# Will this change to a Trainium2 kernel pass its check?

The kernel runs 3 model parts in a row (sana, mpt1b, qwenmoe) on the 8 cores of one Trainium2 chip. It is written with Tile and Bass and kept as a source tree under src/, which a build step joins into one file. The check builds it, runs it in the instruction-level simulator with the race detector on, and compares the outputs with a reference. The source before the change passes.

## The change

~~~diff
--- a/src/common/consts.py
+++ b/src/common/consts.py
@@ -15,18 +15,19 @@
     "eps": ("keep", 832, (P, 4), F32),
     "vecs": ("keep", 864, (ROWS, P), BF),
     "smask": ("keep", 1120, (P, 132), BF),
+    "delta": ("keep", 17504, (P, 16, 16), BF),
+    "pick": ("keep", 18016, (P, 16), BF),
+    "tables": ("work", 27808, (P, 532), F32),
 }
 EPS = (1e-5, 1e-6, -0.5)
 def tables(k):
-    heads = np.arange(P) // 32
-    same = heads[:, None] == heads[None, :]
-    mask = np.concatenate([same, heads[:, None] == np.arange(4)[None, :]], axis=1)
-    k.table["eye"] = k.nc.inline_tensor(np.eye(P, dtype=np.float32), name="eye")
-    k.table["smask"] = k.nc.inline_tensor(mask.astype(np.float32), name="smask")
+    heads, one = np.arange(P) // 32, np.eye(16)
+    same = np.concatenate([heads[:, None] == heads[None, :], heads[:, None] == np.arange(4)[None, :]], axis=1)
+    columns = [np.eye(P), same, np.tile(one.reshape(1, -1), (P, 1)), np.tile(one, (8, 1))]
+    k.table["tables"] = k.nc.inline_tensor(np.concatenate(columns, axis=1).astype(np.float32), name="tables")
 def load(k):
     nc, b = k.nc, k.buf
-    nc.gpsimd.dma_start(out=b["ident"][:], in_=k.table["eye"][:, :]).then_inc(k.sem("ident"), 16)
-    nc.gpsimd.dma_start(out=b["smask"][:], in_=k.table["smask"][:, :]).then_inc(k.sem("smask"), 16)
+    nc.scalar.dma_start(out=b["tables"][:], in_=k.table["tables"][:, :]).then_inc(k.sem("tables"), 16)
     nc.vector.memset(b["vecs"][:], 0.0).then_inc(k.sem("const"), 1)
     nc.vector.memset(b["ones"][:], 1.0).then_inc(k.sem("const"), 1)
     for i, e in enumerate(EPS):
@@ -40,9 +41,17 @@
             parts.append((b["vecs"][row + whole : row + whole + 1, 0 : length % P], source[whole * P : length].unsqueeze(0)))
         for out, in_ in parts:
             nc.scalar.dma_start(out=out, in_=in_).then_inc(k.sem("vecs"), 16)
+def cast_tables(k):
+    nc, b = k.nc, k.buf
+    nc.vector.wait_ge(k.sem("tables"), 16)
+    at = 0
+    for name, width in (("ident", P), ("smask", 132), ("delta", 256), ("pick", 16)):
+        out = b[name][:].rearrange("p a c -> p (a c)") if name == "delta" else b[name][:]
+        nc.vector.tensor_copy(out, b["tables"][:, at : at + width]).then_inc(k.sem("cast"), 1)
+        at += width
 def turn_vectors(k):
     nc, b = k.nc, k.buf
-    nc.tensor.wait_ge(k.sem("ident"), 16)
+    nc.tensor.wait_ge(k.sem("cast"), 1)
     nc.tensor.wait_ge(k.sem("vecs"), 16 * VECTOR_PARTS)
     bank = k.bank[SIDE][:].bitcast(BF)
     flip(nc, bank, [b["vecs"][:, :]], b["ident"]).then_inc(k.full[SIDE], 1)
--- a/src/common/pe.py
+++ b/src/common/pe.py
@@ -7,4 +7,7 @@
         rows, w = block.shape[0], block.shape[1]
         last = nc.tensor.transpose(bank[0:w, j * pitch : j * pitch + rows], block, ident[0:rows, 0:rows])
     return last
+def warm(k, n):
+    for _ in range(n):
+        k.nc.tensor.matmul(k.bank[7][:, 0:128], k.buf["ident"][:], k.buf["ident"][:], start=True, stop=True)
 
--- a/src/common/section.py
+++ b/src/common/section.py
@@ -6,12 +6,14 @@
             self.used = (*self.used, name)
         return super().__getitem__(name)
 @contextmanager
-def section(k, name):
+def section(k, name, apart=()):
     end = k.sem("done." + name)
     k.buf.used = ()
     done = {(end, 1): []}
     with k.tc.tile_critical(name=name, done=done):
         yield
         k.nc.gpsimd.nop().then_inc(end, 1)
-        done[(end, 1)] += [k.buf[n][:] for n in k.buf.used]
+        done[(end, 1)] += [k.buf[n][:] for n in k.buf.used if n not in apart]
+        for n in apart:
+            done[(k.sem("done." + n), 1)] = [k.buf[n][:]]
 
--- a/src/mpt1b/ln_in.py
+++ b/src/mpt1b/ln_in.py
@@ -6,10 +6,9 @@
 OTHER = ((range(0, 5), True), (range(5, 10), True), (range(10, 16), False))
 NORM = ln_rows.RowNorm("mln", 512, 0, LN_IN, (FIRST, OTHER, OTHER), DIM, G_A, None)
 def _rows(k, i):
-    return k.buf["y0"][:, i + 1].rearrange("p r c -> p (r c)")[:, 0:DIM]
+    return k.buf[f"y0_{i + 1}"][:].rearrange("p r c -> p (r c)")[:, 0:DIM]
 def keep_residual(k, i):
-    rows = k.buf["y0"][:, i + 1].rearrange("p r c -> p (r c)")
-    k.nc.sync.wait_ge(arrival(k, "y0", i + 1), 16)
+    rows = k.buf[f"y0_{i + 1}"][:].rearrange("p r c -> p (r c)")
     k.nc.sync.dma_start(out=k.buf["m.res"][:, i, :], in_=rows[:, bass.ds(k.core * COLS, COLS)]).then_inc(k.sem(f"m.res{i}"), 16)
 def measure(k, i):
     k.nc.vector.wait_ge(arrival(k, "y0", i + 1), 16)
@@ -21,4 +20,8 @@
     ln_rows.normalize(k, NORM, i, _rows(k, i), k.buf["m.z"][:, i % 2, :])
 def turn(k, i):
     ln_rows.turn(k, NORM, i, k.buf["m.z"][:, i % 2, :], k.buf["m.h"][:, i])
+def wait_read(k, engine):
+    engine.wait_ge(k.sem("mln_z"), 3)
+    for i in range(3):
+        engine.wait_ge(k.sem(f"m.res{i}"), 16)
 
--- a/src/qwenmoe/attend.py
+++ b/src/qwenmoe/attend.py
@@ -10,10 +10,9 @@
     nc.tensor.wait_ge(k.free[4 + m % 3], m // 3)
     blocks = [b["q.qb"][:, HEAD * h : HEAD * (h + 1)] for h in range(2)]
     flip(nc, bank, blocks, b["ident"], pitch=TOKENS).then_inc(k.full[4 + m % 3], 1)
-    nc.vector.wait_ge(k.sem("delta"), 16)
     nc.vector.wait_ge(k.full[4 + m % 3], m // 3 + 1)
     queries = bank[:, 0:32].rearrange("p (h b) -> p h b", h=2).unsqueeze(3).to_broadcast([P, 2, TOKENS, TOKENS])
-    own = b["q.delta"][:].unsqueeze(1).to_broadcast([P, 2, TOKENS, TOKENS])
+    own = b["delta"][:].unsqueeze(1).to_broadcast([P, 2, TOKENS, TOKENS])
     nc.vector.tensor_tensor(b["q.qm"][:], queries, own, op=ALU.mult).then_inc(k.free[4 + m % 3], 1)
 def score(k):
     nc, b, v, m = k.nc, k.buf, k.sem("att_v"), F_QUERY
@@ -60,7 +59,7 @@
     flip(nc, bank, blocks, b["ident"], pitch=TOKENS).then_inc(k.full[4 + m % 3], 1)
     nc.vector.wait_ge(k.full[4 + m % 3], m // 3 + 1)
     probs = bank[:, 0:64].rearrange("p (g b) -> p g b", g=4).unsqueeze(3).to_broadcast([P, 4, TOKENS, TOKENS])
-    own = b["q.delta"][:].unsqueeze(1).to_broadcast([P, 4, TOKENS, TOKENS])
+    own = b["delta"][:].unsqueeze(1).to_broadcast([P, 4, TOKENS, TOKENS])
     nc.vector.tensor_tensor(b["q.pm"][:], probs, own, op=ALU.mult).then_inc(k.free[4 + m % 3], 1)
 def mix(k):
     nc, b, m, n = k.nc, k.buf, F_PROBS, MIX
--- a/src/qwenmoe/keys.py
+++ b/src/qwenmoe/keys.py
@@ -1,16 +1,7 @@
-import numpy as np
 from src.common.kit import BF, P
 from src.common.pe import flip
 from src.common.stream import filled
-from src.qwenmoe.config import KEYS, TOKENS
-def table(k):
-    one = np.eye(TOKENS, dtype=np.float32)
-    k.table["delta"] = k.nc.inline_tensor(one.reshape(1, -1), name="delta")
-    k.table["pick"] = k.nc.inline_tensor(np.tile(one, (8, 1)), name="pick")
-def load(k):
-    source = k.table["delta"][:, :].to_broadcast([P, TOKENS * TOKENS])
-    k.nc.gpsimd.dma_start(out=k.buf["q.delta"][:].rearrange("p b m -> p (b m)"), in_=source).then_inc(k.sem("delta"), 16)
-    k.nc.gpsimd.dma_start(out=k.buf["q.pick"][:], in_=k.table["pick"][:, :]).then_inc(k.sem("pick"), 16)
+from src.qwenmoe.config import KEYS
 def turn(k, g):
     nc = k.nc
     m, slot = KEYS[g], f"q.K{g // 4}"
--- a/src/qwenmoe/plan.py
+++ b/src/qwenmoe/plan.py
@@ -1,7 +1,7 @@
 from src.common.kit import BF, F32, P
 from src.common.stream import TAIL, narrow
 from src.mpt1b import config as mpt
-from src.qwenmoe.config import CHUNKS, COLS, EXTRA, PAST, QK, ROWS, TOKENS
+from src.qwenmoe.config import CHUNKS, COLS, EXTRA, PAST, QK, ROWS, TOKENS, V
 from src.sana import config as sana
 CORE = ("core_a", "core_b", "hbm")
 SHARDS = {
@@ -10,8 +10,6 @@
     "qwenmoe_k_past": (None, CORE, None, None), "qwenmoe_v_past": (None, CORE, None, None),
 }
 EARLY_BUFFERS = {
-    "q.delta": ("keep", 17504, (P, TOKENS, TOKENS), BF),
-    "q.pick": ("keep", 18016, (P, TOKENS), BF),
     "q.xr": ("ring", TAIL, (TOKENS, 8, COLS), BF),
     "q.xs": ("ring", TAIL + 4096, (ROWS, COLS), BF),
 }
@@ -60,9 +58,9 @@
 def loads(k):
     i, square = k.ins, (CHUNKS, COLS)
     keys = _cache_loads(k, "k", (narrow(0), narrow(1)), (sana.KV + 6, sana.KV + 7))
-    places = {"q": (narrow(10), mpt.V[2]), "k": (narrow(11), mpt.OUT[2]), "v": (("work", 0), mpt.ATTEND[2] + 1)}
+    places = {"q": (("c", 0), None), "k": (("c", 8192), None), "v": (narrow(10), mpt.V[2])}
     first = [(f"q.w{n}", at, square, _chunks(i[f"qwenmoe_w_{n}"][:, :]), after) for n, (at, after) in places.items()]
-    values = _cache_loads(k, "v", (("c", 0), ("c", 8192)), (None, None))
-    last = [("q.wo", narrow(10), square, _chunks(i["qwenmoe_w_o"][:, :]), QK)]
+    values = _cache_loads(k, "v", (("c", 0), ("c", 8192)), (QK, QK))
+    last = [("q.wo", narrow(10), square, _chunks(i["qwenmoe_w_o"][:, :]), V)]
     return keys, first, values + last
 
--- a/src/qwenmoe/rows.py
+++ b/src/qwenmoe/rows.py
@@ -12,7 +12,6 @@
     gather_tokens(k, k.buf["q.parts"][:], k.buf["m.part"][1:ROWS:2, 0, :], arrival(k, "qpart", 0))
 def add_up(k):
     nc, b = k.nc, k.buf
-    nc.tensor.wait_ge(k.sem("pick"), 16)
     nc.tensor.wait_ge(arrival(k, "qx", 0), 16)
     nc.tensor.wait_ge(arrival(k, "qpart", 0), 16)
     residual = b["q.xr"][:].rearrange("t r c -> t (r c)")
@@ -20,7 +19,7 @@
         n, cols = SUM + c, slice(512 * c, 512 * (c + 1))
         acc = k.bank[n % 4][0:TOKENS, :]
         nc.tensor.wait_ge(k.free[n % 4], n // 4)
-        nc.tensor.matmul(acc, b["q.pick"][:], b["q.parts"][:, cols], start=True, stop=False)
+        nc.tensor.matmul(acc, b["pick"][:], b["q.parts"][:, cols], start=True, stop=False)
         nc.tensor.matmul(acc, b["ident"][0:TOKENS, 0:TOKENS], residual[:, cols], start=False, stop=True).then_inc(k.full[n % 4], 1)
         engine, copy = (nc.scalar, nc.scalar.copy) if c % 2 else (nc.vector, nc.vector.tensor_copy)
         engine.wait_ge(k.full[n % 4], n // 4 + 1)
--- a/src/sana/down.py
+++ b/src/sana/down.py
@@ -11,5 +11,9 @@
     nc.vector.wait_ge(k.full[n % 4], n // 4 + 1)
     nc.vector.tensor_tensor(b["ys"][:, t, :], acc, b["x1"][:, t, :], op=ALU.add).then_inc(k.free[n % 4], 1)
     nc.gpsimd.wait_ge(k.free[n % 4], n // 4 + 1)
-    gather_rows(k, b["y0"][:, t], b["ys"][:, t, :], arrival(k, "y0", t))
+    gather_rows(k, b[f"y0_{t}"][:], b["ys"][:, t, :], arrival(k, "y0", t))
+def gathered(k):
+    for t in DOWN_ORDER:
+        k.nc.sync.wait_ge(arrival(k, "y0", t), 16)
+        k.nc.sync.nop().then_inc(k.sem(f"done.y0_{t}"), 1)
 
--- a/src/sana/ln_in.py
+++ b/src/sana/ln_in.py
@@ -6,8 +6,8 @@
 OTHER = ((range(0, 5), True), (range(5, 10), True), (range(10, 18), False))
 NORM = ln_rows.RowNorm("ln", 448, 0, LN_IN, (FIRST, OTHER, OTHER, OTHER), DIM, G_A, B_A)
 def load(k, t):
-    rows = k.ins["sana_x"][t * P : (t + 1) * P, :]
-    k.nc.sync.dma_start(out=k.buf["x"][:, t, :], in_=rows).then_inc(k.sem(f"x{t}"), 16)
+    queue, rows = k.nc.sync if t >= 2 else k.nc.scalar, k.ins["sana_x"][t * P : (t + 1) * P, :]
+    queue.dma_start(out=k.buf["x"][:, t, :], in_=rows).then_inc(k.sem(f"x{t}"), 16)
 def measure(k, t):
     k.nc.vector.wait_ge(k.sem(f"x{t}"), 16)
     ln_rows.measure(k, NORM, t, k.buf["x"][:, t, :])
--- a/src/sana/mix.py
+++ b/src/sana/mix.py
@@ -1,5 +1,6 @@
 from src.common.arena import SIDE
-from src.common.kit import ALU, BF, P
+from src.common.exchange import arrival
+from src.common.kit import ALU, P
 from src.common.outbox import post, turn_out
 from src.sana.config import F_MIX, F_QUERY, GROUPS, MIX, STATE
 def attend(k, t):
@@ -36,4 +37,7 @@
     nc.scalar.copy(b["mixR"][:, t, :], bank[0:32, 256:384]).then_inc(k.free[4 + m % 3], 1)
     nc.gpsimd.wait_ge(k.free[4 + m % 3], m // 3 + 1)
     post(k, b["mixT"], b["mixO"], b["mixR"], "mix", t)
+def wait_gathered(k, engine):
+    for t in range(4):
+        engine.wait_ge(arrival(k, "mix", t), 32)
 
--- a/src/sana/plan.py
+++ b/src/sana/plan.py
@@ -13,7 +13,7 @@
     "mixT": ("b", 0, (P, TILES, CHUNKS, P), BF),
     "h2T": ("a", 0, (P, TILES, CHUNKS, P), BF),
     "hidT": ("b", 0, (P, TILES, CHUNKS, P), BF),
-    "y0": ("c", 0, (P, TILES, 8, COLS), BF),
+    **{f"y0_{t}": ("c", 4480 * t, (P, 8, COLS), BF) for t in range(TILES)},
     "brow": ("keep", 1408, (1, BROW), BF),
     "xres": ("keep", 4832, (P, TILES, COLS), BF),
     "x1": ("keep", 7072, (P, TILES, COLS), F32),
--- a/src/sana/state.py
+++ b/src/sana/state.py
@@ -15,7 +15,7 @@
                 rhs = b["vt"][:, t, cols] if right is None else right
                 last = nc.tensor.matmul(out, b["kt"][:, t, cols], rhs, start=t == 0, stop=t == TILES - 1)
     last.then_inc(k.full[SIDE], 1)
-    nc.vector.wait_ge(k.sem("smask"), 16)
+    nc.vector.wait_ge(k.sem("cast"), 4)
     nc.vector.wait_ge(k.full[SIDE], STATE + 1)
     for g, w in GROUPS:
         state, ksum = bank[0:w, 129 * g : 129 * g + w], bank[0:w, 129 * g + 128 : 129 * g + 129]
--- a/src/sana/up.py
+++ b/src/sana/up.py
@@ -26,4 +26,7 @@
     nc.vector.tensor_copy(b["hidR"][0:24, t, :], bank[0:24, 256:384]).then_inc(k.free[4 + m % 3], 1)
     nc.gpsimd.wait_ge(k.free[4 + m % 3], m // 3 + 1)
     post(k, b["hidT"], b["hidO"], b["hidR"], "hid", t)
+def wait_input(k, engine):
+    for t in range(4):
+        engine.wait_ge(arrival(k, "h2", t), 32)
 
--- a/src/schedule.py
+++ b/src/schedule.py
@@ -1,5 +1,5 @@
 from contextlib import ExitStack
-from src.common import acts, consts, exchange, stream
+from src.common import acts, consts, exchange, pe, stream
 from src.common.arena import open_arena, place
 from src.common.kit import Kit, P
 from src.common.section import section
@@ -27,27 +27,35 @@
         open_arena(stack, k)
         consts.tables(k)
         alibi.table(k)
-        keys.table(k)
         for buffers in (consts.BUFFERS, plan.BUFFERS, m_plan.BUFFERS, m_plan.MLP_BUFFERS, q_plan.EARLY_BUFFERS, q_plan.BUFFERS):
             place(k, buffers)
         first = plan.loads(k)
         m_first, m_ups, m_downs = m_plan.loads(k)
         q_keys, q_first, q_last = q_plan.loads(k)
         stream.place_loads(k, [*first, *m_first, *q_keys, *m_ups, *m_downs, *q_first, *q_last])
-        with section(k, "rows"):
+        tiles = [f"y0_{t}" for t in range(4)]
+        with section(k, "sana", apart=tiles):
             sana_loads(k, [*first, *m_first])
             sana_attention(k)
+            mix.wait_gathered(k, k.nc.sync)
+            stream.issue(k, q_keys[0:1])
             sana_mlp(k)
+            up.wait_input(k, k.nc.sync)
+            stream.issue(k, q_keys[1:2])
+            down.gathered(k)
+        for t in (1, 2, 3, 0):
+            store_rows(k, 0, t, k.buf[tiles[t]])
+        with section(k, "mpt"):
             for i in range(3):
                 m_ln_in.keep_residual(k, i)
-            stream.issue(k, [*q_keys, *m_ups, *m_downs[0:2]])
+            stream.issue(k, [*m_ups, *m_downs[0:2]])
+            m_ln_in.wait_read(k, k.nc.sync)
+            stream.issue(k, q_first[0:2])
             mpt_attention(k)
             m_up.wait_input(k, k.nc.sync)
-            stream.issue(k, [*m_downs[2:4], *q_first])
+            stream.issue(k, [*m_downs[2:4], *q_first[2:3]])
         with section(k, "mlp"):
             mpt_mlp(k)
-        for t in range(4):
-            store_rows(k, 0, t, k.buf["y0"][:, t])
         with section(k, "tokens"):
             qwen_scores(k, q_last)
         store_rows(k, 1, 0, k.buf["m.y1_0"])
@@ -62,26 +70,28 @@
     ln_in.load(k, 1)
     k.core = k.nc.sync.partition_id()
     k.head0 = plan.first_column(k.nc.sync, k.core)
-    stream.issue(k, loads[0:2])
+    stream.issue(k, loads[0:1])
     project.load_head_rows(k)
-    ln_in.load(k, 2)
-    ln_in.load(k, 3)
+    stream.issue(k, loads[1:2])
+    consts.load(k)
+    for t in (2, 3):
+        ln_in.load(k, t)
     stream.issue(k, loads[2:3])
     out.load(k)
     stream.issue(k, loads[3:])
-    consts.load(k)
     project.load_column_rows(k)
     alibi.load(k)
-    keys.load(k)
 def sana_attention(k):
     acts.use(k, acts.LOG_EXP)
     state.clear(k)
     ln_mid.clear(k)
     up.clear(k)
     ln_in.measure(k, 0)
+    consts.cast_tables(k)
     ln_in.normalize(k, 0)
     ln_in.measure(k, 1)
     consts.turn_vectors(k)
+    pe.warm(k, 40)
     ln_in.turn(k, 0)
     for t in range(4):
         project.keys(k, t)
@@ -145,11 +155,12 @@
     m_ln_in.turn(k, 0)
     for i in range(3):
         qkv.keys(k, i)
+        if i < 2:
+            m_ln_in.measure(k, i + 1)
+            m_ln_in.normalize(k, i + 1)
         if i:
             attend.score(k, i - 1)
         if i < 2:
-            m_ln_in.measure(k, i + 1)
-            m_ln_in.normalize(k, i + 1)
             m_ln_in.turn(k, i + 1)
         else:
             attend.mix(k, 0)
@@ -177,8 +188,6 @@
         keys.turn(k, g)
     for m in keys.KEYS[5:]:
         k.nc.gpsimd.wait_ge(k.free[4 + m % 3], m // 3 + 1)
-    for t in range(4):
-        k.nc.gpsimd.wait_ge(exchange.arrival(k, "y0", t), 16)
 def mpt_mlp(k):
     acts.use(k, acts.GELU)
     q_project.load(k)
~~~

## Review

Nothing has been read yet apart from the diff, which moves tables, loads, stores and waits. This look asks what src/schedule.py runs and in which order.

~~~text
$ cat -n src/schedule.py | sed -n '81,160p'
81	    ln_in.measure(k, 0)
82	    ln_in.normalize(k, 0)
83	    ln_in.measure(k, 1)
84	    consts.turn_vectors(k)
85	    ln_in.turn(k, 0)
86	    for t in range(4):
87	        project.keys(k, t)
88	        if t < 3:
89	            ln_in.normalize(k, t + 1)
90	            ln_in.turn(k, t + 1)
91	        if t < 2:
92	            ln_in.measure(k, t + 2)
93	        project.values(k, t)
94	    k.nc.gpsimd.wait_ge(k.sem("door"), 16)
95	    project.query(k, 0)
96	    state.gather(k)
97	    project.query(k, 1)
98	    project.turn_query(k, 0)
99	    mix.attend(k, 0)
100	    project.query(k, 2)
101	    mix.turn(k, 0)
102	    project.turn_query(k, 1)
103	    mix.attend(k, 1)
104	    project.query(k, 3)
105	    mix.turn(k, 1)
106	    project.turn_query(k, 2)
107	    mix.attend(k, 2)
108	    project.turn_query(k, 3)
109	    mix.turn(k, 2)
110	    mix.attend(k, 3)
111	    mix.turn(k, 3)
112	    alibi.make(k)
113	def sana_mlp(k):
114	    acts.use(k, acts.GELU)
115	    out.step(k, 0)
116	    out.step(k, 1)
117	    ln_mid.root(k, 0)
118	    out.step(k, 2)
119	    ln_mid.normalize(k, 0)
120	    ln_mid.turn(k, 0)
121	    ln_mid.root(k, 1)
122	    out.step(k, 3)
123	    ln_mid.normalize(k, 1)
124	    ln_mid.turn(k, 1)
125	    ln_mid.root(k, 2)
126	    up.step(k, 0)
127	    ln_mid.normalize(k, 2)
128	    ln_mid.turn(k, 2)
129	    ln_mid.root(k, 3)
130	    up.step(k, 1)
131	    up.turn(k, 0)
132	    ln_mid.normalize(k, 3)
133	    ln_mid.turn(k, 3)
134	    up.step(k, 2)
135	    up.turn(k, 1)
136	    up.step(k, 3)
137	    up.turn(k, 2)
138	    up.turn(k, 3)
139	    acts.use(k, acts.LOG_EXP)
140	    for i in range(4):
141	        down.step(k, i)
142	def mpt_attention(k):
143	    m_ln_in.measure(k, 0)
144	    m_ln_in.normalize(k, 0)
145	    m_ln_in.turn(k, 0)
146	    for i in range(3):
147	        qkv.keys(k, i)
148	        if i:
149	            attend.score(k, i - 1)
150	        if i < 2:
151	            m_ln_in.measure(k, i + 1)
152	            m_ln_in.normalize(k, i + 1)
153	            m_ln_in.turn(k, i + 1)
154	        else:
155	            attend.mix(k, 0)
156	        qkv.values(k, i)
157	        qkv.turn(k, i)
158	    attend.mix(k, 1)
159	    attend.score(k, 2)
160	    m_out.step(k, 0)
~~~

The lines of src/schedule.py showed the order of the steps, not memory areas. This look asks how arena.py turns an area name and an offset into SBUF bytes.

~~~text
$ cat -n src/common/arena.py | sed -n '1,80p'
1	from concourse import mybir
2	from src.common.kit import F32, P
3	BASE = 16_512
4	REGIONS = {"ring": 103_680, "a": 18_432, "b": 18_432, "c": 17_920, "keep": 18_432, "work": 35_904}
5	ACC, FLIP, SIDE = (0, 1, 2, 3), (4, 5, 6), 7
6	def start_of(region):
7	    names = list(REGIONS)
8	    return BASE + sum(REGIONS[n] for n in names[: names.index(region)])
9	def open_arena(stack, k):
10	    nc = k.nc
11	    assert nc.sbuf_base <= BASE, nc.sbuf_base
12	    slab = nc.sbuf_tensor("arena", [P, BASE + sum(REGIONS.values()) - nc.sbuf_base], mybir.dt.uint8)
13	    stack.enter_context(slab)
14	    for b in range(8):
15	        k.buf[f"bank{b}"] = stack.enter_context(nc.psum_tensor(f"bank{b}", [P, 512], F32))
16	    k.full = [k.sem(f"full{b}") for b in range(8)]
17	    k.free = [k.sem(f"free{b}") for b in range(8)]
18	def place(k, buffers):
19	    for name, (region, offset, shape, dtype) in buffers.items():
20	        size = dtype_size(dtype)
21	        for n in shape[1:]:
22	            size *= n
23	        assert offset % 32 == 0 and offset + size <= REGIONS[region], (name, offset, size)
24	        k.buf[name] = k.nc.alloc_sbuf_tensor_at(name, list(shape), dtype, offset=start_of(region) + offset)
25	def dtype_size(dtype):
26	    return 4 if dtype == F32 else 2
~~~

The lines of src/schedule.py did not show the MPT placements. This look asks which buffers, loads and after values src/mpt1b/plan.py sets.

~~~text
$ cat -n src/mpt1b/plan.py | sed -n '1,80p'
1	from src.common.kit import BF, F32, P
2	from src.common.stream import narrow
3	from src.mpt1b.config import CHUNKS, COLS, DIM, MID, QK, TILES
4	from src.sana import config as sana
5	CORE = ("core_a", "core_b", "hbm")
6	SHARDS = {
7	    "mpt1b_w_q": (None, CORE), "mpt1b_w_k": (None, CORE), "mpt1b_w_v": (None, CORE), "mpt1b_w_o": (None, CORE),
8	    "mpt1b_g_m": (CORE,), "mpt1b_w_up": (None, CORE), "mpt1b_w_down": (CORE, None), "mpt1b_slope": (CORE,),
9	}
10	BUFFERS = {
11	    "m.h": ("a", 0, (P, TILES, CHUNKS, P), BF),
12	    "m.mixT": ("b", 4608, (P, TILES, CHUNKS, P), BF),
13	    "m.h2T": ("a", 0, (P, TILES, CHUNKS, P), BF),
14	    "m.res": ("keep", 4832, (P, TILES, COLS), BF),
15	    "m.x1": ("keep", 7072, (P, TILES, COLS), F32),
16	    "m.alibi": ("keep", 13120, (P, 2, 384), F32),
17	    "m.slope": ("keep", 16192, (P, 2), BF),
18	    "m.neg": ("keep", 17472, (P, 2), F32),
19	    "mmidst": ("keep", 16224, (P, TILES, 1, 6), F32),
20	    "mmidgot": ("keep", 16320, (P, TILES, 8, 6), F32),
21	    "mlnst": ("keep", 16896, (P, TILES, 4, 6), F32),
22	    "mlnmv": ("keep", 17184, (P, TILES, 2), F32),
23	    "mlntmp": ("keep", 17216, (P, TILES), F32),
24	    "mlnr": ("keep", 17248, (P, TILES), F32),
25	    "mmidmv": ("keep", 17280, (P, TILES, 2), F32),
26	    "mmidtmp": ("keep", 17312, (P, TILES), F32),
27	    "mmidr": ("keep", 17344, (P, TILES), F32),
28	    "m.max": ("keep", 17376, (P, 6), F32),
29	    "m.sum": ("keep", 17408, (P, 6), F32),
30	    "m.inv": ("keep", 17440, (P, 6), F32),
31	    "m.qkT": ("work", 0, (P, 4, TILES * P), BF),
32	    "m.v": ("work", 3072, (P, TILES, COLS), BF),
33	    "m.s": ("work", 4608, (P, 2, 384), F32),
34	    "m.p": ("work", 7680, (P, 2, 384), BF),
35	    "m.pT": ("work", 9216, (P, 2, 384), BF),
36	    "m.mixO": ("work", 10976, (P, TILES, COLS), BF),
37	    "m.zs": ("work", 14048, (P, 2, COLS), BF),
38	    "m.h2O": ("work", 15200, (P, TILES, COLS), BF),
39	    "m.z": ("work", 24736, (P, 2, DIM), BF),
40	    "m.gap": ("work", 24736, (P, 2, 384), F32),
41	    "m.qk": ("work", 32928, (P, 2, 512), BF),
42	}
43	MLP_BUFFERS = {
44	    "m.part": ("b", 0, (P, TILES, DIM), BF),
45	    "m.got": ("work", 24736, (P, 2, 8, COLS), BF),
46	    "m.y1_0": ("a", 0, (P, 8, COLS), BF),
47	    "m.y1_1": ("a", 4096, (P, 8, COLS), BF),
48	    "m.ys": ("work", 12512, (P, TILES, COLS), BF),
49	    "m.hid": ("work", 32928, (P, 2, 512), BF),
50	    "m.hidT": ("work", 16736, (P, TILES, 8, P), BF),
51	    "m.y1_2": ("a", 8192, (P, 8, COLS), BF),
52	}
53	def _chunks(source):
54	    return lambda slot: [(slot[:, :, :], source.rearrange("(c p) n -> p c n", p=P))]
55	def loads(k):
56	    i, square, w = k.ins, (CHUNKS, COLS), k.ins["mpt1b_w_up"]
57	    first = [(f"m.w{n}", narrow(8 + j), square, _chunks(i[f"mpt1b_w_{n}"][:, :]), None) for j, n in enumerate("qkvo")]
58	    free = (sana.QUERY + 3, sana.OUT + 3, sana.OUT + 3, sana.UP + 3)
59	    up = [(f"m.up{j}", narrow(2 + j), (4, MID), _chunks(w[512 * j : 512 * (j + 1), :]), free[j]) for j in range(4)]
60	    w = i["mpt1b_w_down"]
61	    free = (sana.DOWN + 3, sana.DOWN + 3, QK[2], QK[2])
62	    down = [(f"m.down{j}", narrow(6 + j), (2, DIM), _chunks(w[COLS * j : COLS * (j + 1), :]), free[j]) for j in range(4)]
63	    return first, up, down
~~~

The lines of src/schedule.py did not show the Qwen placements. This look asks which buffers, loads and after values src/qwenmoe/plan.py sets before the change.

~~~text
$ cat -n src/qwenmoe/plan.py | sed -n '1,70p'
1	from src.common.kit import BF, F32, P
2	from src.common.stream import TAIL, narrow
3	from src.mpt1b import config as mpt
4	from src.qwenmoe.config import CHUNKS, COLS, EXTRA, PAST, QK, ROWS, TOKENS
5	from src.sana import config as sana
6	CORE = ("core_a", "core_b", "hbm")
7	SHARDS = {
8	    "qwenmoe_w_q": (None, CORE), "qwenmoe_w_k": (None, CORE), "qwenmoe_w_v": (None, CORE), "qwenmoe_w_o": (None, CORE),
9	    "qwenmoe_b_q": (CORE,), "qwenmoe_b_k": (CORE,), "qwenmoe_b_v": (CORE,),
10	    "qwenmoe_k_past": (None, CORE, None, None), "qwenmoe_v_past": (None, CORE, None, None),
11	}
12	EARLY_BUFFERS = {
13	    "q.delta": ("keep", 17504, (P, TOKENS, TOKENS), BF),
14	    "q.pick": ("keep", 18016, (P, TOKENS), BF),
15	    "q.xr": ("ring", TAIL, (TOKENS, 8, COLS), BF),
16	    "q.xs": ("ring", TAIL + 4096, (ROWS, COLS), BF),
17	}
18	BUFFERS = {
19	    "q.parts": ("b", 12288, (P, 2048), BF),
20	    "q.rows": ("work", 8192, (TOKENS, 2048), BF),
21	    "q.sq": ("ring", TAIL, (TOKENS, 2048), BF),
22	    "q.h": ("ring", TAIL + 4608, (P, CHUNKS, TOKENS), BF),
23	    "q.qk": ("keep", 1408, (TOKENS, 4, 2, 64), F32),
24	    "q.v": ("keep", 3456, (TOKENS, COLS), F32),
25	    "q.c": ("keep", 4832, (TOKENS, 4, 2, 64), F32),
26	    "q.s": ("work", 10240, (TOKENS, 4, 2, 64), F32),
27	    "q.rot": ("work", 8192, (TOKENS, 4, 2, 64), F32),
28	    "q.qb": ("keep", 11552, (TOKENS, COLS), BF),
29	    "q.qm": ("work", 22880, (P, 2, TOKENS, TOKENS), BF),
30	    "q.sc": ("a", 12288, (TOKENS, 2, EXTRA), F32),
31	    "q.p": ("a", 14368, (TOKENS, 2, EXTRA), F32),
32	    "q.pb": ("a", 16448, (TOKENS, 2, PAST), BF),
33	    "q.res": ("keep", 12064, (TOKENS, COLS), BF),
34	    "q.ss": ("keep", 12576, (TOKENS, 1), F32),
35	    "q.ms": ("keep", 12608, (TOKENS, 1), F32),
36	    "q.root": ("keep", 12640, (TOKENS, 1), F32),
37	    "q.top": ("keep", 12672, (TOKENS, 2), F32),
38	    "q.sum": ("keep", 12704, (TOKENS, 2), F32),
39	    "q.inv": ("keep", 12736, (TOKENS, 2), F32),
40	    "q.pn": ("keep", 12768, (TOKENS, 2), F32),
41	    "q.bias": ("b", 16384, (TOKENS, 3 * COLS), BF),
42	    "q.cos": ("b", 17920, (TOKENS, 64), BF),
43	    "q.sin": ("b", 18048, (TOKENS, 64), BF),
44	    "q.prod": ("keep", 15168, (TOKENS, 2, 128), F32),
45	    "q.pm": ("work", 0, (P, 4, TOKENS, TOKENS), BF),
46	    "q.mx": ("work", 2048, (TOKENS, COLS), BF),
47	    "q.mixO": ("work", 2560, (P, 32), BF),
48	    "q.ys": ("work", 3136, (TOKENS, COLS), BF),
49	    "q.y2": ("work", 3648, (TOKENS, 8, COLS), BF),
50	    "q.mixT": ("keep", 10144, (P, 8, 32), BF),
51	}
52	def _chunks(source):
53	    return lambda slot: [(slot[:, :, :], source.rearrange("(c p) n -> p c n", p=P))]
54	def _cache(source):
55	    return lambda slot: [(slot[:, :, :], source.rearrange("b h (p s) e -> p (b h) (s e)", p=P))]
56	def _cache_loads(k, which, places, after):
57	    past = k.ins[f"qwenmoe_{which}_past"]
58	    name = which.upper()
59	    return [(f"q.{name}{j}", places[j], (16, 256), _cache(past[8 * j : 8 * j + 8]), after[j]) for j in range(2)]
60	def loads(k):
61	    i, square = k.ins, (CHUNKS, COLS)
62	    keys = _cache_loads(k, "k", (narrow(0), narrow(1)), (sana.KV + 6, sana.KV + 7))
63	    places = {"q": (narrow(10), mpt.V[2]), "k": (narrow(11), mpt.OUT[2]), "v": (("work", 0), mpt.ATTEND[2] + 1)}
64	    first = [(f"q.w{n}", at, square, _chunks(i[f"qwenmoe_w_{n}"][:, :]), after) for n, (at, after) in places.items()]
65	    values = _cache_loads(k, "v", (("c", 0), ("c", 8192)), (None, None))
66	    last = [("q.wo", narrow(10), square, _chunks(i["qwenmoe_w_o"][:, :]), QK)]
67	    return keys, first, values + last
~~~

The plans use job numbers by name without their values. This look asks for the values of the step numbers.

~~~text
$ grep -rnE '^[A-Z_0-9, ]+ ?= ' src
src/mpt1b/ln_mid.py:4:NORM = ln_cols.ColumnNorm("mmid", COLS, F_MID, (128, 128), G_M, None)
src/mpt1b/config.py:1:TILES = 3
src/mpt1b/config.py:2:DIM = 2048
src/mpt1b/config.py:3:CHUNKS = 16
src/mpt1b/config.py:4:COLS = 256
src/mpt1b/config.py:5:HEAD = 128
src/mpt1b/config.py:6:SCALE = 0.088388348
src/mpt1b/config.py:7:MID = 1024
src/mpt1b/config.py:8:QK, V, SCORE, ATTEND, OUT = (28, 30, 34), (29, 33, 39), (31, 35, 42), (37, 40, 45), (44, 47, 48)
src/mpt1b/config.py:9:UP = ((49, 50), (55, 62), (68, 71))
src/mpt1b/config.py:10:DOWN = ((51, 52, 53, 54), (63, 66, 67, 70), (72, 73, 75, 76))
src/mpt1b/config.py:11:LN_IN, PROBS, F_MID, F_UP = 28, 37, (43, 48, 49), ((54, 55), (56, 59), (62, 63))
src/mpt1b/config.py:12:TURN, REDUCE, SIDE_END = 2, 5, 8
src/mpt1b/config.py:13:G_A, G_M = 42, 58
src/mpt1b/plan.py:5:CORE = ("core_a", "core_b", "hbm")
src/mpt1b/plan.py:6:SHARDS = {
src/mpt1b/plan.py:10:BUFFERS = {
src/mpt1b/plan.py:43:MLP_BUFFERS = {
src/mpt1b/ln_in.py:5:FIRST = ((range(0, 5), False), (range(5, 10), True), (range(10, 16), False))
src/mpt1b/ln_in.py:6:OTHER = ((range(0, 5), True), (range(5, 10), True), (range(10, 16), False))
src/mpt1b/ln_in.py:7:NORM = ln_rows.RowNorm("mln", 512, 0, LN_IN, (FIRST, OTHER, OTHER), DIM, G_A, None)
src/qwenmoe/config.py:1:TOKENS = 16
src/qwenmoe/config.py:2:DIM = 2048
src/qwenmoe/config.py:3:CHUNKS = 16
src/qwenmoe/config.py:4:COLS = 256
src/qwenmoe/config.py:5:HEAD = 128
src/qwenmoe/config.py:6:PAST = 256
src/qwenmoe/config.py:7:SCALE = 0.088388348
src/qwenmoe/config.py:8:ROWS = 32
src/qwenmoe/config.py:9:SUM, QK, V, SCORE, MIX, OUT, ACC_END = 56, 60, 61, 64, 69, 74, 77
src/qwenmoe/config.py:10:KEYS = (44, 45, 46, 47, 50, 51, 52, 53)
src/qwenmoe/config.py:11:RMS, F_QUERY, F_PROBS, F_MIX, FLIP_END = 57, 58, 60, 61, 64
src/qwenmoe/config.py:12:G_A = 60
src/qwenmoe/config.py:13:BIAS_PARTS, ANGLE_PARTS = 3, 2
src/qwenmoe/config.py:14:EPS = 1e-6
src/qwenmoe/config.py:15:EXTRA = 260
src/qwenmoe/plan.py:6:CORE = ("core_a", "core_b", "hbm")
src/qwenmoe/plan.py:7:SHARDS = {
src/qwenmoe/plan.py:12:EARLY_BUFFERS = {
src/qwenmoe/plan.py:18:BUFFERS = {
(90 lines in all)
~~~

The plans put q.K0 and q.K1 at ring 0 and 8192, q.V0 at c 0, and m.z over work 24736 to 32928, which covers the new tables. Hazards to close: tables against m.z, y0 against q.wq, q.wk against q.V1, bank 7 in warm. This look asks who reads bank 7 in turn_vectors.

~~~text
$ cat -n src/common/consts.py | sed -n '1,60p'
1	import numpy as np
2	from src.common.arena import SIDE
3	from src.common.kit import BF, F32, P
4	from src.common.pe import flip
5	VECTORS = (
6	    ("sana_g_a", 0, 2240), ("sana_b_a", 18, 2240), ("sana_g_m", 36, 280), ("sana_b_m", 39, 280),
7	    ("mpt1b_g_a", 42, 2048), ("mpt1b_g_m", 58, 256), ("qwenmoe_g_a", 60, 2048),
8	)
9	ROWS = 76
10	VECTOR_PARTS = 11
11	BUFFERS = {
12	    "ident": ("keep", 0, (P, P), BF),
13	    "ones": ("keep", 256, (P, P), BF),
14	    "cols": ("keep", 512, (P, 80), F32),
15	    "eps": ("keep", 832, (P, 4), F32),
16	    "vecs": ("keep", 864, (ROWS, P), BF),
17	    "smask": ("keep", 1120, (P, 132), BF),
18	}
19	EPS = (1e-5, 1e-6, -0.5)
20	def tables(k):
21	    heads = np.arange(P) // 32
22	    same = heads[:, None] == heads[None, :]
23	    mask = np.concatenate([same, heads[:, None] == np.arange(4)[None, :]], axis=1)
24	    k.table["eye"] = k.nc.inline_tensor(np.eye(P, dtype=np.float32), name="eye")
25	    k.table["smask"] = k.nc.inline_tensor(mask.astype(np.float32), name="smask")
26	def load(k):
27	    nc, b = k.nc, k.buf
28	    nc.gpsimd.dma_start(out=b["ident"][:], in_=k.table["eye"][:, :]).then_inc(k.sem("ident"), 16)
29	    nc.gpsimd.dma_start(out=b["smask"][:], in_=k.table["smask"][:, :]).then_inc(k.sem("smask"), 16)
30	    nc.vector.memset(b["vecs"][:], 0.0).then_inc(k.sem("const"), 1)
31	    nc.vector.memset(b["ones"][:], 1.0).then_inc(k.sem("const"), 1)
32	    for i, e in enumerate(EPS):
33	        last = nc.vector.memset(b["eps"][:, i : i + 1], e)
34	    last.then_inc(k.sem("const"), 1)
35	    nc.scalar.wait_ge(k.sem("const"), 1)
36	    for name, row, length in VECTORS:
37	        whole, source = length // P, k.ins[name]
38	        parts = [(b["vecs"][row : row + whole, :], source[0 : whole * P].rearrange("(k p) -> k p", p=P))]
39	        if length % P:
40	            parts.append((b["vecs"][row + whole : row + whole + 1, 0 : length % P], source[whole * P : length].unsqueeze(0)))
41	        for out, in_ in parts:
42	            nc.scalar.dma_start(out=out, in_=in_).then_inc(k.sem("vecs"), 16)
43	def turn_vectors(k):
44	    nc, b = k.nc, k.buf
45	    nc.tensor.wait_ge(k.sem("ident"), 16)
46	    nc.tensor.wait_ge(k.sem("vecs"), 16 * VECTOR_PARTS)
47	    bank = k.bank[SIDE][:].bitcast(BF)
48	    flip(nc, bank, [b["vecs"][:, :]], b["ident"]).then_inc(k.full[SIDE], 1)
49	    nc.vector.wait_ge(k.full[SIDE], 1)
50	    nc.vector.tensor_copy(b["cols"][:, 0:ROWS], bank[:, 0:ROWS]).then_inc(k.free[SIDE], 1)
~~~

The grep did not show the code of ln_rows.py. This look asks what ln_rows.py waits and increments, since mln_z is now awaited.

~~~text
$ grep -rnE . src/common/ln_rows.py
1:from dataclasses import dataclass
2:from src.common.kit import ACT, ALU, BF, P
3:from src.common.norm import inverse_root, stats
4:from src.common.pe import flip
5:@dataclass(frozen=True)
6:class RowNorm:
7:    tag: str
8:    piece: int
9:    eps: int
10:    first: int
11:    groups: tuple
12:    width: int
13:    gain: int
14:    bias: int | None
15:def measure(k, s, i, rows):
16:    nc, b = k.nc, k.buf
17:    v, a = k.sem(s.tag + "_v"), k.sem(s.tag + "_a")
18:    mv = b[s.tag + "mv"]
19:    stats(nc, b[s.tag + "st"][:, i], rows, s.piece).then_inc(v, 1)
20:    nc.vector.wait_ge(v, 2 * i + 1)
21:    nc.vector.bn_aggr(mv[:, i, :], b[s.tag + "st"][:, i].rearrange("p c s -> p (c s)")).then_inc(v, 1)
22:    nc.scalar.wait_ge(v, 2 * i + 2)
23:    out, scratch = b[s.tag + "r"][:, i : i + 1], b[s.tag + "tmp"][:, i : i + 1]
24:    inverse_root(nc, out, scratch, mv[:, i, 1:2], b["eps"][:, s.eps : s.eps + 1], a, 2 * i)
25:def normalize(k, s, i, rows, out):
26:    nc, b = k.nc, k.buf
27:    nc.vector.wait_ge(k.sem(s.tag + "_a"), 2 * i + 2)
28:    mean, root = b[s.tag + "mv"][:, i, 0:1], b[s.tag + "r"][:, i : i + 1]
29:    nc.vector.tensor_scalar(out, rows, mean, root, ALU.subtract, ALU.mult).then_inc(k.sem(s.tag + "_z"), 1)
30:def turn(k, s, i, rows, h):
31:    nc, b = k.nc, k.buf
32:    nc.tensor.wait_ge(k.sem(s.tag + "_z"), i + 1)
33:    for g, (chunks, by_act) in enumerate(s.groups[i]):
34:        m = s.first + 3 * i + g
35:        bank = k.bank[4 + m % 3][:].bitcast(BF)
36:        if m >= 3:
37:            nc.tensor.wait_ge(k.free[4 + m % 3], m // 3)
38:        blocks = [rows[:, P * c : min(P * (c + 1), s.width)] for c in chunks]
39:        flip(nc, bank, blocks, b["ident"]).then_inc(k.full[4 + m % 3], 1)
40:        engine = nc.scalar if by_act else nc.vector
(57 lines in all)
~~~

The lines above did not show the users of q.wq, q.wk and q.wv. This look asks for the Qwen project code: which steps read q.wq, q.wk and q.wv and increment full for QK and V.

~~~text
$ grep -rnE . src/qwenmoe/project.py
1:from src.common.arena import SIDE
2:from src.common.kit import ALU
3:from src.common.pe import chain
4:from src.common.stream import filled
5:from src.mpt1b.config import REDUCE
6:from src.qwenmoe.config import ANGLE_PARTS, BIAS_PARTS, CHUNKS, COLS, QK, RMS, ROWS, TOKENS, V
7:def load(k):
8:    nc, b, i = k.nc, k.buf, k.ins
9:    for j, name in enumerate("qkv"):
10:        source = i[f"qwenmoe_b_{name}"][:].unsqueeze(0).to_broadcast([TOKENS, COLS])
11:        nc.scalar.dma_start(out=b["q.bias"][:, COLS * j : COLS * (j + 1)], in_=source).then_inc(k.sem("q.bias"), 16)
12:    for name in ("cos", "sin"):
13:        source = i["qwenmoe_" + name][:, :].to_broadcast([TOKENS, 64])
14:        nc.scalar.dma_start(out=b["q." + name][:], in_=source).then_inc(k.sem("q.angles"), 16)
15:def keep_residual(k):
16:    k.nc.sync.wait_ge(k.free[SIDE], REDUCE + 1)
17:    k.nc.sync.dma_start(out=k.buf["q.res"][:], in_=k.buf["m.ys"][1:ROWS:2, 0, :]).then_inc(k.sem("q.res"), 16)
18:def project(k):
19:    nc, b = k.nc, k.buf
20:    nc.tensor.wait_ge(k.free[4 + RMS % 3], RMS // 3 + 1)
21:    for n, names in ((QK, "qk"), (V, "v")):
22:        nc.tensor.wait_ge(k.free[n % 4], n // 4)
23:        for g, name in enumerate(names):
24:            nc.tensor.wait_ge(filled(k, "q.w" + name), 16)
25:            pairs = [(b["q.h"][:, c, :], b["q.w" + name][:, c, :]) for c in range(CHUNKS)]
26:            last = chain(nc, k.bank[n % 4][0:TOKENS, COLS * g : COLS * (g + 1)], pairs)
27:        last.then_inc(k.full[n % 4], 1)
28:    nc.vector.wait_ge(k.sem("q.bias"), 16 * BIAS_PARTS)
29:    nc.vector.wait_ge(k.sem("rms_p"), 1)
30:    for n, out, first in ((QK, b["q.qk"][:].rearrange("t g s e -> t (g s e)"), 0), (V, b["q.v"][:], 2 * COLS)):
31:        width = out.shape[1]
32:        nc.vector.wait_ge(k.full[n % 4], n // 4 + 1)
33:        bias = b["q.bias"][:, first : first + width]
34:        nc.vector.scalar_tensor_tensor(out, k.bank[n % 4][0:TOKENS, 0:width], b["q.root"][:], bias, ALU.mult, ALU.add).then_inc(k.free[n % 4], 1)
35:def rotate(k):
36:    nc, b, v = k.nc, k.buf, k.sem("rot_v")
37:    eight = lambda x: b[x][:].rearrange("t g s e -> t (g s) e")
38:    nc.vector.wait_ge(k.sem("q.angles"), 16 * ANGLE_PARTS)
39:    nc.vector.wait_ge(k.free[QK % 4], QK // 4 + 1)
40:    for out, angle in (("q.c", "q.cos"), ("q.s", "q.sin")):
(47 lines in all)
~~~

The SIDE bank 7 is read by VectorE at consts.py line 50, and warm then writes 128 F32 columns of bank 7 with no wait. This look asks what the matmuls in state.py wait for, and so what follows warm on bank 7.

~~~text
$ grep -rnE . src/sana/state.py
1:from src.common.arena import SIDE
2:from src.common.kit import ALU
3:from src.sana.config import GROUPS, KV, STATE, TILES
4:def clear(k):
5:    k.nc.vector.memset(k.buf["saug"][:], 0.0)
6:def gather(k):
7:    nc, b, bank = k.nc, k.buf, k.bank[SIDE]
8:    for n in (KV + 6, KV + 7):
9:        nc.tensor.wait_ge(k.free[n % 4], n // 4 + 1)
10:    nc.tensor.wait_ge(k.free[SIDE], STATE)
11:    for g, w in GROUPS:
12:        cols = slice(128 * g, 128 * g + w)
13:        for out, right in ((bank[0:w, 129 * g : 129 * g + w], None), (bank[0:w, 129 * g + 128 : 129 * g + 129], b["ones"][:, 0:1])):
14:            for t in range(TILES):
15:                rhs = b["vt"][:, t, cols] if right is None else right
16:                last = nc.tensor.matmul(out, b["kt"][:, t, cols], rhs, start=t == 0, stop=t == TILES - 1)
17:    last.then_inc(k.full[SIDE], 1)
18:    nc.vector.wait_ge(k.sem("smask"), 16)
19:    nc.vector.wait_ge(k.full[SIDE], STATE + 1)
20:    for g, w in GROUPS:
21:        state, ksum = bank[0:w, 129 * g : 129 * g + w], bank[0:w, 129 * g + 128 : 129 * g + 129]
22:        nc.vector.tensor_tensor(b["saug"][0:w, g, 0:w], state, b["smask"][0:w, 0:w], op=ALU.mult)
23:        last = nc.vector.tensor_scalar(b["saug"][0:w, g, 128:132], b["smask"][0:w, 128:132], ksum, None, ALU.mult)
24:    last.then_inc(k.free[SIDE], 1)
~~~

The lines so far did not show the rules of tile_critical. Open hazard: the store of y0 may now run beside the loads of q.wq and q.wk. This look asks whether docs describe done, its waits, and PSUM races between engines.

~~~text
$ grep -rnE 'tile_critical|done=|race detector' docs
(library or docs, not printed)
~~~

The docs grep pointed to 02-tile.md lines 118 to 160. This look asks which waits a section with several done keys gives the y0 stores.

~~~text
$ cat -n docs/trainium-docs/programming-models/02-tile.md | sed -n '116,170p'
(library or docs, not printed)
~~~

Bank 7 is one tensor of 512 F32 columns and state.py is a later writer behind free[SIDE]. The docs grep pointed to 02-psum.md lines 189 to 206. This look asks whether a matmul and a VectorE read of one bank without order are reported.

~~~text
$ cat -n docs/trainium-docs/memories/02-psum.md | sed -n '180,212p'
(library or docs, not printed)
~~~

02-psum.md says that the race detector reports unordered accesses of two engines to the same bank and 32-partition quadrant, whatever their bytes. 02-tile.md says that, with done=, Tile treats tensors that alloc_sbuf_tensor_at placed on shared bytes under different names as aliases (not those for which the kernel builds its own SBTensorHandle), and that it orders accesses to aliases in code between sections and where a section begins or ends, but not within a body. Still open: other steps' waits not read. Does the check report bank 7?

## Verdict

1. The change merges the tables into one load with casts, gives y0 four tiles that are stored early, puts q.wq and q.wk in c, moves the MPT norm and adds 40 warm matmuls.
2. Bank 7 weighs most. turn_vectors (consts.py 48 to 50) flips vecs into bank 7, increments full[7], and VectorE copies columns 0 to 75 and increments free[7]. Before, the next writer of bank 7 was state.gather, which waits for free[SIDE] at state.py line 10. Now warm writes 128 F32 columns of bank 7 from TensorE directly after the flip, without a wait for free[7]. Nothing orders these writes with the VectorE read: the race detector should fire.
3. y0 against q.wq and q.wk: the stores stand outside the sections, and with done= Tile orders accesses to aliases placed under different names there and at the edges; wait_read covers normalize (mln_z 3) and the m.res copies. Closed.
4. q.V0 and q.V1 in c wait for full of QK 60, whose chains read q.wq and q.wk (project.py 21 to 27); q.wo waits for V 61, which reads q.wv. Closed.
5. tables ends at work 29936 and meets m.z, written by VectorE, the engine of the casts, but only after its wait for cast 4 in state.gather; m.gap ends at 27808. Closed.
6. A cycle from the moved norm: the waits of the other steps were not all read, so this is open but weighs little.

Forecast: data race.

## The check

~~~text
tile_stack_sana_mpt1b_qwenmoe.py: 42 modules, 1610 lines
E   concourse.bass_interp.WorkerRaceCondition: Worker process crashed during simulation: 1 (exit code 1), 2 (exit code 1), 3 (exit code 1), 4 (exit code 1), 5 (exit code 1), 6 (exit code 1), 7 (exit code 1), 8 (exit code 1)
E   Worker 1 raised bass_rust.PsumBankConflict: PSUM bank conflict (core 0): DVE READ(bank7) and the earlier PE WRITE(bank7) both use PSUM bank 7, partitions 0-31, and nothing orders them: the earlier instruction is PE instruction #41 and engine DVE is only synchronized with PE instructions through #1. Two engines may not access one 2048-byte PSUM bank within the same 32-partition quadrant at the same time, reads included and whether or not their bytes overlap (here partitions 0-127 on PE and 0-127 on DVE): the bank is one single-ported RAM per partition and the hardware does not arbitrate. On trn2 the NEFF runs to completion and NRT reports TRAINIUM_NC_ERROR_TYPE_PSUM_COLLISION (NRT_EXEC_COMPLETED_WITH_ERR, code 1004), a colliding read can return corrupted data and a colliding Activation or DVE write is mostly dropped; measured for every pairing of a PE write, an Activation read or write and a DVE read or write in one block, clean across quadrants and across banks. Order the two with a semaphore wait, or put them on different banks. (neuron-cc's scheduler fences such pairs, in a pas
E   Prior Instruction I-399 :  PE Matmult out=[dt.float32@bank7_set:[[512, 128], [1, 128]]] in=[dt.bfloat16@timed_kernel/ident_94_set:[[128, 128], [1, 128]], dt.bfloat16@timed_kernel/ident_94_set:[[128, 128], [1, 128]]] start_tensor_calc=True stop_tensor_calc=True tile_size=(128, 128) tile_position=(0, 0)  layer=timed_kernel
E   Current Instruction I-359 : DVE TensorCopy wait:S[full7]>=1 out=[dt.float32@timed_kernel/cols_96_set:[[80, 128], [1, 76]]] in=[dt.bfloat16@bank7_set:[[1024, 128], [1, 76]]]  update:S[free7]++1 layer=timed_kernel
E   Prior WRITE AP: PhysicalAccessPattern(ap=[[512, 128], [1, 128]], offset=0, dtype=dt.float32, dynamic_ap_info=None, memref='bank7', memsetref='bank7_set', shape_register=None, bass_ap=None)
E   Current READ AP: PhysicalAccessPattern(ap=[[1024, 128], [1, 76]], offset=0, dtype=dt.bfloat16, dynamic_ap_info=None, memref='bank7', memsetref='bank7_set', shape_register=None, bass_ap=None)
E   Prior Instruction Traceback:
E     File "test_sim_stack_sana_mpt1b_qwenmoe.py", line 1161, in test_tile_stack_sana_mpt1b_qwenmoe
E       _rtest()
E     File "test_sim_stack_sana_mpt1b_qwenmoe.py", line 867, in test_tile_stack_sana_mpt1b_qwenmoe
E       _ret = tile_stack_sana_mpt1b_qwenmoe_kernel(tc, ins, outs)
E     File "src/main.py:8, in tile_stack_sana_mpt1b_qwenmoe_kernel
E       schedule__run(tc, ins, outs)
E     File "src/schedule.py:39, in schedule__run
E       schedule__sana_attention(k)
E     File "src/schedule.py:94, in schedule__sana_attention
E       common_pe__warm(k, 40)
E     File "src/common/pe.py:12, in common_pe__warm
E       k.nc.tensor.matmul(k.bank[7][:, 0:128], k.buf["ident"][:], k.buf["ident"][:], start=True, stop=True)
E   Current Instruction Traceback:
E     File "test_sim_stack_sana_mpt1b_qwenmoe.py", line 1161, in test_tile_stack_sana_mpt1b_qwenmoe
E       _rtest()
E     File "test_sim_stack_sana_mpt1b_qwenmoe.py", line 867, in test_tile_stack_sana_mpt1b_qwenmoe
E       _ret = tile_stack_sana_mpt1b_qwenmoe_kernel(tc, ins, outs)
E     File "src/main.py:8, in tile_stack_sana_mpt1b_qwenmoe_kernel
E       schedule__run(tc, ins, outs)
E     File "src/schedule.py:39, in schedule__run
E       schedule__sana_attention(k)
E     File "src/schedule.py:93, in schedule__sana_attention
E       common_consts__turn_vectors(k)
E     File "src/common/consts.py:59, in common_consts__turn_vectors
E       nc.vector.tensor_copy(b["cols"][:, 0:common_consts__ROWS], bank[:, 0:common_consts__ROWS]).then_inc(k.free[common_arena__SIDE], 1)
E   (The other workers' errors are in this exception's `raised`, and on stderr.)
1 failed
~~~

## Finding the cause

The check reports the open point: VectorE's read of bank 7 at consts.py line 59 and the PE write at pe.py line 12 have no order. This look asks which steps use which bank, to find one with no reader while warm runs.

~~~text
$ grep -rnE 'bank\[|bank\{|warm' src
src/mpt1b/down.py:18:        last = chain(nc, k.bank[n % 4][:, :], pairs, first=g == 0, close=g == 1)
src/mpt1b/down.py:24:    copy(out, k.bank[n % 4][:, :]).then_inc(k.free[n % 4], 1)
src/mpt1b/down.py:34:    total = k.bank[SIDE][:, 0:COLS]
src/mpt1b/up.py:15:    chain(nc, k.bank[n % 4][:, :], pairs).then_inc(k.full[n % 4], 1)
src/mpt1b/up.py:20:    nc.scalar.activation(b["m.hid"][:, g, :], k.bank[n % 4][:, :], ACT.Gelu_apprx_tanh).then_inc(k.free[n % 4], 1)
src/mpt1b/up.py:26:    bank = k.bank[4 + m % 3][:].bitcast(BF)
src/mpt1b/up.py:32:    nc.vector.tensor_copy(out, bank[:, 0:512]).then_inc(k.free[4 + m % 3], 1)
src/mpt1b/attend.py:14:        nc.tensor.matmul(k.bank[n % 4][:, 0:width], q, keys, start=True, stop=True).then_inc(k.full[n % 4], 1)
src/mpt1b/attend.py:23:        nc.vector.scalar_tensor_tensor(s, k.bank[n % 4][:, 0:width], SCALE, bias, ALU.mult, ALU.add).then_inc(k.free[n % 4], 1)
src/mpt1b/attend.py:41:        bank = k.bank[4 + m % 3][:].bitcast(BF)
src/mpt1b/attend.py:49:        nc.scalar.copy(b["m.pT"][:, h, 0:width], bank[:, 0:width]).then_inc(k.free[4 + m % 3], 1)
src/mpt1b/attend.py:54:        acc = k.bank[n % 4][:, 0:P]
src/mpt1b/qkv.py:18:    nc.scalar.copy(b["m.qk"][:, i % 2, :], k.bank[n % 4][:, :]).then_inc(k.free[n % 4], 1)
src/mpt1b/qkv.py:24:    nc.vector.tensor_copy(k.buf["m.v"][:, i, :], k.bank[n % 4][:, 0:COLS]).then_inc(k.free[n % 4], 1)
src/mpt1b/qkv.py:29:    return chain(k.nc, k.bank[n % 4][:, cols], pairs)
src/mpt1b/qkv.py:35:    bank = k.bank[SIDE][:].bitcast(BF)
src/mpt1b/qkv.py:39:    nc.vector.tensor_copy(out, bank[:, 0:512].rearrange("p (g f) -> p g f", g=4)).then_inc(k.free[SIDE], 1)
src/mpt1b/out.py:13:    acc = k.bank[n % 4][:, 0:COLS]
src/qwenmoe/project.py:26:            last = chain(nc, k.bank[n % 4][0:TOKENS, COLS * g : COLS * (g + 1)], pairs)
src/qwenmoe/project.py:34:        nc.vector.scalar_tensor_tensor(out, k.bank[n % 4][0:TOKENS, 0:width], b["q.root"][:], bias, ALU.mult, ALU.add).then_inc(k.free[n % 4], 1)
src/qwenmoe/rows.py:20:        acc = k.bank[n % 4][0:TOKENS, :]
src/qwenmoe/rows.py:38:    bank = k.bank[4 + m % 3][:].bitcast(BF)
src/qwenmoe/rows.py:46:    turned = bank[:, 0 : CHUNKS * TOKENS].rearrange("p (c t) -> p c t", c=CHUNKS)
src/qwenmoe/attend.py:8:    bank = k.bank[4 + m % 3][:].bitcast(BF)
src/qwenmoe/attend.py:14:    queries = bank[:, 0:32].rearrange("p (h b) -> p h b", h=2).unsqueeze(3).to_broadcast([P, 2, TOKENS, TOKENS])
src/qwenmoe/attend.py:26:        chain(nc, k.bank[n % 4][0:TOKENS, 0:PAST], pairs).then_inc(k.full[n % 4], 1)
src/qwenmoe/attend.py:36:        nc.vector.tensor_scalar(b["q.sc"][:, h, 0:PAST], k.bank[n % 4][0:TOKENS, 0:PAST], SCALE, None, ALU.mult).then_inc(k.free[n % 4], 1)
src/qwenmoe/attend.py:55:    bank = k.bank[4 + m % 3][:].bitcast(BF)
src/qwenmoe/attend.py:61:    probs = bank[:, 0:64].rearrange("p (g b) -> p g b", g=4).unsqueeze(3).to_broadcast([P, 4, TOKENS, TOKENS])
src/qwenmoe/attend.py:76:        last = chain(nc, k.bank[n % 4][0:TOKENS, HEAD * h : HEAD * (h + 1)], pairs)
src/qwenmoe/attend.py:82:        last = nc.vector.scalar_tensor_tensor(b["q.mx"][:, cols], b["q.v"][:, cols], b["q.pn"][:, h : h + 1], k.bank[n % 4][0:TOKENS, cols], ALU.mult, ALU.add)
src/qwenmoe/attend.py:86:    bank = k.bank[4 + m % 3][:].bitcast(BF)
src/qwenmoe/attend.py:91:    nc.vector.tensor_copy(b["q.mixO"][:], bank[:, 0:32]).then_inc(k.free[4 + m % 3], 1)
src/qwenmoe/out.py:11:    acc = k.bank[n % 4][0:TOKENS, 0:COLS]
src/qwenmoe/keys.py:8:    bank = k.bank[4 + m % 3][:].bitcast(BF)
src/qwenmoe/keys.py:16:    copy(part, bank[:, :]).then_inc(k.free[4 + m % 3], 1)
src/sana/mix.py:13:    acc = k.bank[n % 4]
src/sana/mix.py:36:    nc.scalar.copy(b["mixO"][:, t, :], bank[:, 0:256])
src/sana/mix.py:37:    nc.scalar.copy(b["mixR"][:, t, :], bank[0:32, 256:384]).then_inc(k.free[4 + m % 3], 1)
src/sana/project.py:45:    acc = k.bank[n % 4][:, 0:HEAD_COLS]
(61 lines in all)
~~~

The printed lines give banks 4 to 6 to flips 0 to 2 of the first row norm through 4 + m % 3; the list was cut off at 40 of 61 lines. This patch asks whether the check passes with the warm matmuls on bank 6.

The message names VectorE's copy out of bank 7 (I-359, consts.py line 59) and an earlier PE matmul into bank 7 (I-399, pe.py line 12). turn_vectors flips vecs into bank 7 and increments full[7]; VectorE waits for full[7] >= 1 and then reads columns 0 to 75. schedule.py line 94, added by the change, calls pe.warm(k, 40) right behind the flip, and warm writes bank 7 with no wait for free[7], which the copy increments. The 40 matmuls follow the flip on PE while the copy may still be pending, and full[7] covers the flip, not the matmuls. Bank 6 is first used by the flips of ln_in.turn, issued by PE behind the warm matmuls, so its first reader is ordered after them by full[6].

~~~diff
--- a/src/common/pe.py
+++ b/src/common/pe.py
@@ -9,5 +9,5 @@
     return last
 def warm(k, n):
     for _ in range(n):
-        k.nc.tensor.matmul(k.bank[7][:, 0:128], k.buf["ident"][:], k.buf["ident"][:], start=True, stop=True)
+        k.nc.tensor.matmul(k.bank[6][:, 0:128], k.buf["ident"][:], k.buf["ident"][:], start=True, stop=True)
 
~~~

The bank 7 conflict should go, because no PE write to bank 7 stands between the flip and the VectorE copy. The kernel likely passes; the waits of ln_mid, out and down that were not all read remain a small risk.

~~~text
tile_stack_sana_mpt1b_qwenmoe.py: 42 modules, 1610 lines
Relative error of output 0 in the simulator: 2.831e-03
Relative error of output 1 in the simulator: 4.248e-03
Relative error of output 2 in the simulator: 5.190e-03
1 passed
~~~

## Why

In src/common/consts.py, turn_vectors lets PE flip vecs into bank 7 and increment full7; VectorE waits for full7 >= 1, copies columns 0 to 75 into cols and increments free7. The changed src/schedule.py calls pe.warm(k, 40) next, and warm wrote 128 F32 columns of bank 7 with no wait for free7. full7 covers the flip, not those matmuls, and the run ended in PsumBankConflict between the copy and a warm matmul. With only the bank in src/common/pe.py changed from 7 to 6, the check passed.

To carry away: the version that failed had PE matmuls into bank 7 after the flip without a wait for the copy's free7, while in the source before the change and in the version that passed, PE's next writes to bank 7, in state.gather, stand behind a wait on free7.

Read before the verdict: src/schedule.py:81-160, src/common/arena.py:1-80, src/mpt1b/plan.py:1-80, src/qwenmoe/plan.py:1-70, src/common/consts.py:1-60, docs/trainium-docs/programming-models/02-tile.md:116-170, docs/trainium-docs/memories/02-psum.md:180-212.
